# Will this change to a Trainium2 kernel pass its check?

The kernel runs 3 model parts in a row (w2v, aftf, olmo1) on the 8 cores of one Trainium2 chip. It is written with Tile and Bass and kept as a source tree under src/, which a build step joins into one file. The check builds it, runs it in the instruction-level simulator with the race detector on, and compares the outputs with a reference. The source before the change passes.

## The change

~~~diff
--- a/src/olmo1/fold.py
+++ b/src/olmo1/fold.py
@@ -24,7 +24,11 @@
         s.dve.wait(self.scaled[self.i - 1])
         s.last(s.dve, low, g, t)
         self.added.append(s.dve.tick(nc.vector.scalar_tensor_tensor(out=low[:, k, :], in0=low[:, k, :], scalar=g[:, k : k + 1], in1=t[:, :], op0=ALU.mult, op1=ALU.add)))
-def steps(K, fold, n):
+def steps(K, fold, n=None):
+    left = len(fold.todo) + 1 - fold.i
+    n = left if n is None else min(n, left)
+    if not n:
+        return
     with section(K, f"fold{fold.c}{fold.i}") as s:
         fold.into(s, None)
         for _ in range(n):
--- a/src/schedule.py
+++ b/src/schedule.py
@@ -38,7 +38,6 @@
         load.cast(K, 16, 39)
         near.weigh(K)
         qkv.run(K, 0)
-        near.flip(K)
         load.residual(K)
         qkv.run(K, 1, load.second(K) + aftf_load.early(K))
         aftf_load.vectors(K)
@@ -73,8 +72,9 @@
         project.columns(K, B)
         x1()
         gather(K, "hB_d", "hB_s")
+        near.flip(K)
         fold = olmo1_fold.Fold(K, 0)
-        olmo1_fold.steps(K, fold, 5)
+        olmo1_fold.steps(K, fold, 4)
         warm.run(K, 40)
         mix.run(K, aftf_load.late(K))
         scatter(K, "mix2_d", "mix2_s")
@@ -87,17 +87,17 @@
             project.columns(K, p)
             gather(K, p.hd, p.h)
         stores.send_stripes(K, a["y0_root"], w2v.A.stripes, a["yA"])
-        olmo1_fold.steps(K, fold, 4)
+        olmo1_fold.steps(K, fold)
         load_(K, "olmo1_1", olmo1_load.gate_up(K, "up10", "up11", "gate11"))
         mlp.run(K, B, (3,), (0, 1))
     fold = olmo1_fold.Fold(K, 1)
     with exchange.round_of(K, 5, "p2_0_d0", "p2_0_d1", "z3_d", "pB_d0", "pB_d1"):
+        olmo1_fold.steps(K, fold, 4)
         mlp.run(K, C, range(4), range(4), loads=olmo1_load.gate_up(K, "gate10") + olmo1_load.down(K, "dn00", "dn01"))
         scatter(K, "p2_0_d0", "p2_0_s0")
-        olmo1_fold.steps(K, fold, 9)
         mlp.run(K, C, downs=range(4, 8))
         scatter(K, "p2_0_d1", "p2_0_s1")
-        mlp.run(K, B, downs=(2, 3, 4))
+        mlp.run(K, B, downs=(2, 3, 4), beside=fold, every=2)
         finish.run(K, C, ("stg2", 2))
         olmo1_enter.run(K, a["y2"])
         mlp.run(K, B, downs=(5, 6))
@@ -106,8 +106,9 @@
         mlp.run(K, B, downs=(7,))
         mlp.run(K, D, range(4))
         down.residual(K)
-        olmo1_fold.steps(K, fold, 8)
-        mlp.run(K, D, downs=range(8))
+        olmo1_fold.steps(K, fold, 6)
+        mlp.run(K, D, downs=range(8), beside=fold, every=2)
+        olmo1_fold.steps(K, fold)
         z3()
         scatter(K, "pB_d0", "pB_s0")
         scatter(K, "pB_d1", "pB_s1")
@@ -116,21 +117,21 @@
     with exchange.round_of(K, 12, "p2_1_d0", "p2_1_d1", "y0_root", "y1_root", *names):
         scatter(K, "p2_1_d0", "p2_1_s0")
         scatter(K, "p2_1_d1", "p2_1_s1")
-        gateup.quarter(K, 0)
-        gateup.quarter(K, 1)
+        for q in range(4):
+            gateup.quarter(K, q)
+        for c in range(2):
+            down.part(K, c)
+            scatter(K, f"p3_d{c}", f"p3_s{c}")
         finish.run(K, B)
         stores.send_stripes(K, a["y0_root"], w2v.B.stripes, a["yB"])
-        gateup.quarter(K, 2)
-        gateup.quarter(K, 3)
+        for c in range(2, 4):
+            down.part(K, c)
+            scatter(K, f"p3_d{c}", f"p3_s{c}")
         finish.run(K, D)
         stores.send_stripes(K, a["y1_root"], ((0, 1), (256, 1)), a["y2"])
-        for c in range(5):
-            if c < 4:
-                down.part(K, c)
-                scatter(K, f"p3_d{c}", f"p3_s{c}")
-            if c:
-                down.total(K, c - 1)
-                stores.send_rows(K, a[f"y2_root{c - 1}"], a[f"y3_{c - 1}"])
+        for c in range(4):
+            down.total(K, c)
+            stores.send_rows(K, a[f"y2_root{c}"], a[f"y3_{c}"])
     stores.store(K, 0, a["y0_root"])
     stores.store(K, 1, a["y1_root"])
     for c in range(4):
--- a/src/w2v/enter.py
+++ b/src/w2v/enter.py
@@ -20,13 +20,15 @@
         full = s.pe.n
         for k in range(8):
             empty(K, s, (s.act, s.dve)[k % 2], a["h0_0"][:, k, :], a.half(k)[:, 0:BLOCK], k, (s.pe, full))
+        for e in (s.act, s.dve):
+            s.free((e, e.n), a["h0_0"])
         s.dve.wait(ready)
         s.pe.wait(s.dve.tick(norms.normalize(nc, a["xe1"][:, :], a["xe1"][:, :], sc)))
         row_columns(K, s)
         s.last(s.pe, a["ident"], a["xe1"], *(a[f"xt{t}"] for t in range(TILES)))
         s.last(s.pool, st, a["power"])
         for e in (s.act, s.dve):
-            s.last(e, a["h0_0"], a["h0_s"], a["vec1"], st, *a.pair)
+            s.last(e, a["h0_s"], a["vec1"], st, *a.pair)
 def stats(K, s, t):
     return norms.stats(s, K.nc, K.A[f"xt{t}"], K.A["st1"][:, t, :])
 def std(K, s, t0, t1, ready):
~~~

## Review

The diff moves fold steps, near.flip, the round 12 order and the release of h0_0. From the schedule hunks: which order of sections, rounds and loads surrounds the first moved calls?

~~~text
$ cat -n src/schedule.py | sed -n '1,80p'
1	from src.aftf import enter, mix, near
2	from src.aftf import groups as aftf_groups
3	from src.aftf import load as aftf_load
4	from src.aftf import plan as aftf_plan
5	from src.common import arena, consts, exchange, finish, mlp, project, stores, warm
6	from src.common.context import Kernel
7	from src.olmo1 import down, gateup
8	from src.olmo1 import enter as olmo1_enter
9	from src.olmo1 import fold as olmo1_fold
10	from src.olmo1 import load as olmo1_load
11	from src.olmo1 import plan as olmo1_plan
12	from src.w2v import attend, load, qkv
13	from src.w2v import enter as w2v_enter
14	from src.w2v import config as w2v
15	from src.w2v import plan as w2v_plan
16	from src.w2v.groups import GROUP
17	PLAN = {**consts.PLAN, **w2v_plan.PLAN, **aftf_plan.PLAN, **olmo1_plan.PLAN}
18	def run(tc, ins, outs):
19	    nc = tc.nc
20	    with nc.sbuf_tensor("arena", [128, arena.SIZE // 4], arena.F32) as slab:
21	        K = Kernel(tc, ins, outs, arena.Arena(nc, slab, PLAN))
22	        with tc.manual_schedule():
23	            stages(K)
24	def stages(K):
25	    a, load_ = K.A, K.stream.issue
26	    A, B, (C, D), P = GROUP["A"], GROUP["B"], aftf_groups.STRIPES, aftf_groups.PROJECT
27	    load_(K, "first", load.first(K))
28	    K.read_rank()
29	    load.norm_vectors(K)
30	    consts.make(K)
31	    load_(K, "heads", load.entered(K) + load.heads(K) + aftf_load.positions(K) + load.kept(K))
32	    load.other_vectors(K)
33	    with exchange.round_of(K, 6, "h0_1", "mixA_d", "mixB_d", "hA_d", "pA_d0", "pA_d1"):
34	        load.cast(K, 0, 16)
35	        w2v_enter.run(K)
36	        gather(K, "h0_1", "h0_s")
37	        load.biases(K)
38	        load.cast(K, 16, 39)
39	        near.weigh(K)
40	        qkv.run(K, 0)
41	        near.flip(K)
42	        load.residual(K)
43	        qkv.run(K, 1, load.second(K) + aftf_load.early(K))
44	        aftf_load.vectors(K)
45	        olmo1_load.vectors(K)
46	        aftf_load.biases(K)
47	        both = attend.Attend(K, (w2v.A, w2v.B))
48	        attend.steps(K, both, 12)
49	        scatter(K, "mixA_d", "mixA_s")
50	        olmo1_load.cast(K)
51	        attend.steps(K, both, 4)
52	        project.matmuls(K, A)
53	        project.norm(K, A)
54	        project.columns(K, A)
55	        gather(K, "hA_d", "hA_s")
56	        attend.steps(K, both, 4)
57	        mlp.run(K, A, range(4), loads=olmo1_load.gate_up(K, "up00", "up01", "gate00", "gate01"))
58	        mlp.run(K, A, downs=range(4))
59	        scatter(K, "pA_d0", "pA_s0")
60	        mlp.run(K, A, downs=range(4, 8))
61	        pA = scatter(K, "pA_d1", "pA_s1", later=True)
62	        attend.steps(K, both, 5)
63	        pA()
64	        scatter(K, "mixB_d", "mixB_s")
65	        aftf_load.cast(K)
66	    with exchange.round_of(K, 6, "x1_d", "hB_d", "mix2_d", "h2_d0", "h2_d1", "y0_root"):
67	        finish.run(K, A, ("stg2", 0))
68	        enter.run(K, a["yA"])
69	        project.matmuls(K, B)
70	        project.columns(K, aftf_groups.ENTER)
71	        x1 = gather(K, "x1_d", "x1_s", later=True)
72	        project.norm(K, B)
73	        project.columns(K, B)
74	        x1()
75	        gather(K, "hB_d", "hB_s")
76	        fold = olmo1_fold.Fold(K, 0)
77	        olmo1_fold.steps(K, fold, 5)
78	        warm.run(K, 40)
79	        mix.run(K, aftf_load.late(K))
80	        scatter(K, "mix2_d", "mix2_s")
~~~

Lines 33 to 80 show near.flip between the two qkv.run calls before, and fold 0 begun at 76 after gather hB. From the fold hunk: what is todo, and what does one step wait for and release?

~~~text
$ cat -n src/olmo1/fold.py | sed -n '1,60p'
1	from src.common.section import section
2	from src.common.types import ALU
3	class Fold:
4	    def __init__(self, K, c):
5	        self.K, self.c, self.i, self.scaled, self.added = K, c, 0, [], []
6	        self.todo = [(w, k) for w in ("up", "gate") for k in range(8)]
7	    def into(self, s, _):
8	        self.s = s
9	    def step(self):
10	        if self.i < len(self.todo):
11	            self.scaled.append(self.scale(*self.todo[self.i]))
12	        if 0 < self.i <= len(self.todo):
13	            self.add(*self.todo[self.i - 1])
14	        self.i += 1
15	    def scale(self, w, k):
16	        s, a, nc = self.s, self.K.A, self.K.nc
17	        high, g, t = a[f"{w}{self.c}1"], a["vec3"], a[f"ft{self.c}{self.i % 3}"]
18	        s.last(s.dve, high, g, t)
19	        s.dve.wait(*self.added[-2:-1])
20	        return s.dve.tick(nc.vector.tensor_scalar(out=t[:, :], in0=high[:, k, :], scalar1=g[:, 8 + k : 9 + k], scalar2=None, op0=ALU.mult))
21	    def add(self, w, k):
22	        s, a, nc = self.s, self.K.A, self.K.nc
23	        low, g, t = a[f"{w}{self.c}0"], a["vec3"], a[f"ft{self.c}{(self.i - 1) % 3}"]
24	        s.dve.wait(self.scaled[self.i - 1])
25	        s.last(s.dve, low, g, t)
26	        self.added.append(s.dve.tick(nc.vector.scalar_tensor_tensor(out=low[:, k, :], in0=low[:, k, :], scalar=g[:, k : k + 1], in1=t[:, :], op0=ALU.mult, op1=ALU.add)))
27	def steps(K, fold, n):
28	    with section(K, f"fold{fold.c}{fold.i}") as s:
29	        fold.into(s, None)
30	        for _ in range(n):
31	            fold.step()
~~~

The first lines of schedule.py stopped at 80, before the hunks of rounds 5 and 12. From the hunk at 87 on: which calls stand between the fold steps, the mlp.run calls and the end of the rounds?

~~~text
$ cat -n src/schedule.py | sed -n '81,150p'
81	        olmo1_fold.steps(K, fold, 8)
82	        mlp.run(K, B, (0, 1))
83	        project.matmuls(K, P)
84	        project.norm(K, P)
85	        mlp.run(K, B, (2,))
86	        for p in (C, D):
87	            project.columns(K, p)
88	            gather(K, p.hd, p.h)
89	        stores.send_stripes(K, a["y0_root"], w2v.A.stripes, a["yA"])
90	        olmo1_fold.steps(K, fold, 4)
91	        load_(K, "olmo1_1", olmo1_load.gate_up(K, "up10", "up11", "gate11"))
92	        mlp.run(K, B, (3,), (0, 1))
93	    fold = olmo1_fold.Fold(K, 1)
94	    with exchange.round_of(K, 5, "p2_0_d0", "p2_0_d1", "z3_d", "pB_d0", "pB_d1"):
95	        mlp.run(K, C, range(4), range(4), loads=olmo1_load.gate_up(K, "gate10") + olmo1_load.down(K, "dn00", "dn01"))
96	        scatter(K, "p2_0_d0", "p2_0_s0")
97	        olmo1_fold.steps(K, fold, 9)
98	        mlp.run(K, C, downs=range(4, 8))
99	        scatter(K, "p2_0_d1", "p2_0_s1")
100	        mlp.run(K, B, downs=(2, 3, 4))
101	        finish.run(K, C, ("stg2", 2))
102	        olmo1_enter.run(K, a["y2"])
103	        mlp.run(K, B, downs=(5, 6))
104	        olmo1_enter.columns(K)
105	        z3 = gather(K, "z3_d", "z3_s", later=True)
106	        mlp.run(K, B, downs=(7,))
107	        mlp.run(K, D, range(4))
108	        down.residual(K)
109	        olmo1_fold.steps(K, fold, 8)
110	        mlp.run(K, D, downs=range(8))
111	        z3()
112	        scatter(K, "pB_d0", "pB_s0")
113	        scatter(K, "pB_d1", "pB_s1")
114	    load_(K, "olmo1_2", olmo1_load.down(K, "dn10", "dn11"))
115	    names = [f"p3_d{c}" for c in range(4)] + [f"y2_root{c}" for c in range(4)]
116	    with exchange.round_of(K, 12, "p2_1_d0", "p2_1_d1", "y0_root", "y1_root", *names):
117	        scatter(K, "p2_1_d0", "p2_1_s0")
118	        scatter(K, "p2_1_d1", "p2_1_s1")
119	        gateup.quarter(K, 0)
120	        gateup.quarter(K, 1)
121	        finish.run(K, B)
122	        stores.send_stripes(K, a["y0_root"], w2v.B.stripes, a["yB"])
123	        gateup.quarter(K, 2)
124	        gateup.quarter(K, 3)
125	        finish.run(K, D)
126	        stores.send_stripes(K, a["y1_root"], ((0, 1), (256, 1)), a["y2"])
127	        for c in range(5):
128	            if c < 4:
129	                down.part(K, c)
130	                scatter(K, f"p3_d{c}", f"p3_s{c}")
131	            if c:
132	                down.total(K, c - 1)
133	                stores.send_rows(K, a[f"y2_root{c - 1}"], a[f"y3_{c - 1}"])
134	    stores.store(K, 0, a["y0_root"])
135	    stores.store(K, 1, a["y1_root"])
136	    for c in range(4):
137	        stores.store(K, 2, a[f"y2_root{c}"], 512 * c)
138	def gather(K, dst, src, later=False):
139	    return exchange.gather(K, K.A[dst][:, :, :], K.A[src][:, :, :], later)
140	def scatter(K, dst, src, later=False):
141	    return exchange.scatter(K, K.A[dst][:, :, :], K.A[src][:, :, :], later)
~~~

Fold walks 16 blocks, up first, in 17 steps; fold 0 keeps 17 (4, 8, 5), and fold 1 now starts before mlp.run of C and passes itself as beside. Line 91 loads up10, up11, gate11 and line 95 gate10. From beside in the diff: how does mlp.run call into and step, and where are its tiles released?

~~~text
$ cat -n src/common/mlp.py | sed -n '1,80p'
1	from src.common.section import section
2	from src.common.types import ACTF
3	def chunks(T):
4	    n = 8 if 8 * T <= 512 else 4
5	    return [(r, n) for r in range(0, 8, n)]
6	class Banks:
7	    def __init__(self, K, s):
8	        self.K, self.s, self.i, self.emptied = K, s, 0, []
9	    def take(self, n):
10	        self.s.pe.wait(*self.emptied[-2:-1] if self.i > 1 else ())
11	        self.i += 1
12	        return self.K.A.bank(6 + (self.i - 1) % 2)[:, 0:n]
13	    def give(self, mark):
14	        self.emptied.append(mark)
15	        return mark
16	def up(K, s, p, banks, tiles):
17	    nc, a, T = K.nc, K.A, p.T
18	    h, w, hid = a[p.hd], a[p.wup], a[p.hid]
19	    for j in tiles:
20	        for r0, nr in chunks(T):
21	            ps = banks.take(nr * T)
22	            for k in range(8):
23	                cols = h[:, r0 : r0 + nr, T * k : T * k + T]
24	                mm = nc.tensor.matmul(ps, lhsT=w[:, k, 128 * j : 128 * j + 128], rhs=cols, start=k == 0, stop=k == 7)
25	            s.act.wait(s.pe.tick(mm))
26	            b, out = a[p.vec][:, p.bup + j : p.bup + j + 1], hid[:, j, r0 * T : r0 * T + nr * T]
27	            s.last(s.pe, h, w)
28	            s.last(s.act, hid, a[p.vec], a.pair[3])
29	            banks.give(s.act.tick(nc.scalar.activation(out=out, in_=ps, func=ACTF.Gelu_apprx_tanh, bias=b)))
30	            yield
31	def down(K, s, p, banks, tiles):
32	    nc, a, T = K.nc, K.A, p.T
33	    w, hid = a[p.wdn], a[p.hid]
34	    s.pe.wait(*banks.emptied[-1:])
35	    for j in tiles:
36	        for r0, nr in chunks(T):
37	            ps = banks.take(nr * T)
38	            for k in range(4):
39	                mm = nc.tensor.matmul(ps, lhsT=w[:, k, 128 * j : 128 * j + 128], rhs=hid[:, k, r0 * T : r0 * T + nr * T], start=k == 0, stop=k == 3)
40	            e, copy = ((s.dve, nc.vector.tensor_copy), (s.act, nc.scalar.copy))[banks.i % 2]
41	            e.wait(s.pe.tick(mm))
42	            out = a[f"{p.ps}{j // 4}"]
43	            s.last(s.pe, w, hid)
44	            s.last(e, out, a.pair[3])
45	            banks.give(e.tick(copy(out[:, r0 : r0 + nr, T * (j % 4) : T * (j % 4) + T], ps.rearrange("p (s t) -> p s t", t=T))))
46	            yield
47	def run(K, p, ups=(), downs=(), beside=None, loads=(), every=1):
48	    a = K.A
49	    with section(K, f"mlp_{p.hid}_{len(ups)}{len(downs)}") as s:
50	        banks = Banks(K, s)
51	        if beside:
52	            beside.into(s, (4,))
53	        for steps in (up(K, s, p, banks, ups), down(K, s, p, banks, downs)):
54	            for _ in steps:
55	                if banks.i == 1:
56	                    K.stream.put(K, s, loads, (s.pe, 1))
57	                if beside and banks.i % every == 0:
58	                    beside.step()
~~~

Fold 1 writes ft10 to ft12 and up10 and reads up11 and vec3. From the PLAN join at schedule.py line 17 and these tiles: at which offsets do they lie, and which tiles precede them there?

~~~text
$ cat -n src/olmo1/plan.py | sed -n '1,80p'
1	from src.common.types import BF16, F32
2	KB = 1024
3	AT = {"gate00": 0, "gate01": 8, "up00": 46, "up01": 54, "gate10": 86, "gate11": 8, "up10": 16, "up11": 54}
4	SPAN = {"gate00": (2, 15), "up00": (2, 15), "gate01": (2, 8), "up01": (2, 8), "gate10": (10, 16), "up10": (11, 16), "gate11": (9, 15), "up11": (9, 15)}
5	DOWN = {"dn00": (70, 13), "dn01": (78, 13), "dn10": (165, 16), "dn11": (26, 16)}
6	PLAN = {
7	    **{n: (o * KB, (128, 8, 512), BF16, *SPAN[n]) for n, o in AT.items()},
8	    **{n: (o * KB, (128, 2, 2048), BF16, since, 17) for n, (o, since) in DOWN.items()},
9	    **{f"ft0{i}": ((16 + i) * KB, (128, 512), BF16, 6, 9) for i in range(3)},
10	    **{f"ft1{i}": ((62 + i) * KB, (128, 512), BF16, 12, 15) for i in range(3)},
11	    "z3_s": (67 * KB, (128, 8, 32), BF16, 15, 16),
12	    "z3_d": (135 * KB, (128, 8, 256), BF16, 11, 16),
13	    **{f"hid3_s{q}": ((62 + q) * KB, (128, 2, 256), BF16, 16, 17) for q in range(4)},
14	    "sg0": (193 * KB, (128, 256), F32, 16, 16),
15	    "sg1": (194 * KB, (128, 256), F32, 16, 16),
16	    "y1T": (66 * KB, (128, 256), BF16, 15, 17),
17	    **{f"p3_s{ch}": ((102, 104, 114, 116)[ch] * KB, (128, 8, 128), BF16, 17, 17) for ch in range(4)},
18	    **{f"p3_d{ch}": ((127 + 2 * ch) * KB, (128, 8, 128), BF16, 16, 17) for ch in range(4)},
19	    **{f"y3T{ch}": (67 * KB + 512 + 256 * (ch % 2), (128, 128), BF16, 17, 17) for ch in range(2)},
20	    **{f"y3T{ch}": (66 * KB + 512 + 256 * (ch % 2), (128, 128), BF16, 17, 17) for ch in (2, 3)},
21	    **{f"y3_{ch}": ((121 + ch) * KB, (32, 512), BF16, 17, 17) for ch in range(4)},
22	    "vec3": (197 * KB + 320, (128, 16), F32, 0, 15),
23	    "vec3_b": (197 * KB + 384, (128, 16), BF16, 0, 5),
24	}
~~~

mlp.run steps beside only after a bank count divisible by every and calls into(s, (4,)); plan line 10 gives ft10 to ft12 62 to 65 KB from epoch 12 on, and line 3 puts up11 at 54 KB. From section and s.last: what do entering, leaving, last, free and tick do with waits and counts?

~~~text
$ cat -n src/common/section.py | sed -n '1,80p'
1	from contextlib import contextmanager
2	ENGINES = ("tensor", "scalar", "vector", "gpsimd")
3	def whole(t):
4	    return t[tuple(slice(None) for _ in t.shape)]
5	class Clock:
6	    def __init__(self, section, engine, sem):
7	        self.section, self.engine, self.sem, self.n, self.seen = section, engine, sem, 0, {}
8	    def tick(self, step):
9	        step.then_inc(self.sem, 1)
10	        self.n += 1
11	        return self, self.n
12	    def wait(self, *marks):
13	        for clock, n in marks:
14	            if clock.section is self.section and self.seen.get(clock, 0) < n:
15	                self.seen[clock] = n
16	                self.engine.wait_ge(clock.sem, n)
17	class Section:
18	    def __init__(self, nc, sems, done):
19	        self.done, self.at_end, self.loads = done, {}, {}
20	        self.sp = Clock(self, nc.sync, None)
21	        self.clocks = [Clock(self, getattr(nc, e), sem) for e, sem in zip(ENGINES, sems)]
22	        self.pe, self.act, self.dve, self.pool = self.clocks
23	    def free(self, mark, *tensors):
24	        self.done.setdefault((mark[0].sem, mark[1]), []).extend(map(whole, tensors))
25	    def last(self, clock, *tensors):
26	        for t in tensors:
27	            self.at_end[clock, t.name] = t
28	    def close(self):
29	        for (clock, _), t in self.at_end.items():
30	            self.free((clock, clock.n), t)
31	        for c in self.clocks:
32	            if c.n:
33	                self.done.setdefault((c.sem, c.n), [])
34	@contextmanager
35	def section(K, name):
36	    done = {}
37	    with K.nc.named_scope(name), K.tc.tile_critical(name=name, done=done):
38	        s = Section(K.nc, K.sems, done)
39	        yield s
40	        s.close()
~~~

PLAN is joined from tuples, but the olmo1 plan shows no tiles that precede ft10 to ft12 at 62 to 65 KB. From that join: which tiles of the aftf plan lie where, and between which epochs?

~~~text
$ grep -rnE 'KB|F32, |BF16, [0-9*]|\bT=|GROUP =|STRIPES|Group\(' src/aftf/plan.py
2:KB = 1024
4:    "pos": (42 * KB, (128, 4, 512), BF16, 0, 9),
5:    "nearT": (156 * KB + 256, (128, 1280), BF16, 0, 10),
6:    "wq2": (22 * KB, (128, 8, 128), BF16, 0, 10),
7:    "wk2": (24 * KB, (128, 8, 128), BF16, 0, 10),
8:    "wv2": (20 * KB, (128, 8, 128), BF16, 0, 10),
9:    "wup2": (26 * KB, (128, 8, 512), BF16, 0, 14),
10:    "wdn2": (34 * KB, (128, 4, 1024), BF16, 0, 14),
11:    "wo2": (70 * KB, (128, 8, 1024), BF16, 8, 12),
12:    "x1_s": (123 * KB + 512, (128, 8, 64), BF16, 8, 10),
13:    "x1_d": (135 * KB, (128, 8, 512), BF16, 7, 10),
14:    "heT": (62 * KB, (128, 512), BF16, 10, 10),
15:    "hvT": (63 * KB, (128, 512), BF16, 10, 10),
16:    "sig": (64 * KB, (128, 512), BF16, 10, 10),
17:    "heN": (65 * KB, (128, 4, 128), BF16, 10, 10),
18:    "hvN": (66 * KB, (128, 4, 128), BF16, 10, 10),
19:    "rden": (114 * KB, (128, 512), F32, 10, 10),
20:    "mix2_s": (119 * KB, (128, 8, 64), BF16, 10, 12),
21:    "mix2_d": (120 * KB, (128, 8, 64), BF16, 10, 12),
22:    "xC": (110 * KB, (64, 1024), F32, 8, 15),
23:    "zg2": (205 * KB, (64, 1024), BF16, 8, 15),
24:    **{f"h2_s{h}": (124 * KB + 512 + 512 * h, (128, 8, 32), BF16, 12, 14) for h in range(2)},
25:    **{f"h2_d{h}": ((127 + 4 * h) * KB, (128, 8, 256), BF16, 10, 14) for h in range(2)},
26:    **{f"hid2_{h}": ((155 + 2 * h) * KB, (128, 4, 256), BF16, 14, 14) for h in range(2)},
27:    **{f"p2_{h}_s{j}": ((165 + 8 * h + 2 * j) * KB, (128, 8, 128), BF16, 14, 15) for h in range(2) for j in range(2)},
28:    **{f"p2_{h}_d{j}": ((169 + 8 * h + 2 * j) * KB, (128, 8, 128), BF16, 10, 15) for h in range(2) for j in range(2)},
29:    "y2": (42 * KB, (64, 1024), BF16, 15, 17),
30:    "bo2": (199 * KB, (64, 1024), BF16, 5, 8),
31:    "bd2": (201 * KB, (64, 1024), BF16, 5, 15),
32:    "vec2": (197 * KB + 160, (128, 40), F32, 0, 15),
33:    "vec2_b": (198 * KB, (128, 40), BF16, 0, 7),
34:    "stg2": (197 * KB + 512, (128, 3, 16), F32, 4, 15),
35:    "negmax": (198 * KB + 512, (128, 8), F32, 0, 10),
36:    "bkrow": (198 * KB + 128, (1, 128), BF16, 0, 10),
~~~

The tile tuples of the olmo1 plan do not say how sharing is enforced. From arena.Arena at schedule.py line 21: what does the arena do with offset and epochs between successive owners?

~~~text
$ cat -n src/common/arena.py | sed -n '1,80p'
1	from src.common.types import BF16, F32
2	SIZE = 207 * 1024
3	PAIRS = 4
4	def width(shape, dtype):
5	    n = 4 if dtype == F32 else 2
6	    for d in shape[1:]:
7	        n *= d
8	    return n
9	def check(plan):
10	    rows = [(o, o + width(s, t), a, b, n) for n, (o, s, t, a, b) in plan.items()]
11	    for i, (lo, hi, a, b, n) in enumerate(rows):
12	        assert hi <= SIZE and lo % 32 == 0, f"{n} ends at {hi}"
13	        for lo2, hi2, a2, b2, n2 in rows[:i]:
14	            assert hi <= lo2 or hi2 <= lo or b < a2 or b2 < a, f"{n} and {n2} share bytes in stages {max(a, a2)}..{min(b, b2)}"
15	class Arena:
16	    def __init__(self, nc, slab, plan):
17	        check(plan)
18	        base = nc.lookup_mloc(slab).addr
19	        self.t = {n: nc.alloc_sbuf_tensor_at(n, list(s), t, offset=base + o) for n, (o, s, t, _, _) in plan.items()}
20	        for name, shape in (("y0_root", [1280, 1024]), ("y1_root", [512, 1024]), *((f"y2_root{c}", [256, 512]) for c in range(4))):
21	            self.t[name] = nc.dram_tensor(name, shape, BF16)
22	        self.pair = [nc.alloc_psum_tensor(f"pair{i}", [128, 2, 512], F32) for i in range(PAIRS)]
23	    def __getitem__(self, name):
24	        return self.t[name]
25	    def bank(self, i):
26	        return self.pair[i // 2][:, i % 2, :]
27	    def half(self, i):
28	        return self.pair[i // 2][:, i % 2, :].bitcast(BF16)
~~~

The arena checks bytes by epochs typed in the plans, so the arena does not check an order moved in schedule.py; marks of another section are skipped in Clock.wait. Still open are the sources of near.flip, the readers of h0_0, and p3_s before finish.run. From the PLAN join: which w2v tiles overlap those offsets?

~~~text
$ grep -rnE 'KB, \(|nearT|"near|vec1\b.*KB|def flip|def weigh|h0_0|bank\(|a\.half\(|T=' src/w2v
src/w2v/groups.py:7:        T=g.mine, mix=f"mix{n}_d", w="wo1", x="x" + n, z="zg", h=f"h{n}_s", scratch="stg1", row="AB".index(n), vec="vec1", gain=GM, bias=BM, eps=EPS,
src/w2v/plan.py:4:    **{f"xt{t}": ((46 + 2 * t) * KB, (128, 1024), BF16, 0, 0) for t in range(5)},
src/w2v/plan.py:5:    "xe1": (56 * KB, (80, 1024), BF16, 0, 0),
src/w2v/plan.py:6:    "h0_s": (58 * KB, (128, 8, 80), BF16, 0, 1),
src/w2v/plan.py:7:    "h0_0": (0, (128, 8, 640), BF16, 0, 1),
src/w2v/plan.py:8:    "h0_1": (10 * KB, (128, 8, 640), BF16, 0, 1),
src/w2v/plan.py:9:    "wq1": (121 * KB, (128, 8, 128), BF16, 0, 1),
src/w2v/plan.py:10:    "wk1": (123 * KB, (128, 8, 128), BF16, 0, 1),
src/w2v/plan.py:11:    "wv1": (125 * KB, (128, 8, 128), BF16, 0, 1),
src/w2v/plan.py:12:    "vT": (190 * KB, (128, 640), BF16, 1, 1),
src/w2v/plan.py:13:    "qA": (135 * KB, (128, 512), BF16, 1, 6),
src/w2v/plan.py:14:    "qB": (136 * KB, (128, 768), BF16, 1, 6),
src/w2v/plan.py:16:    "v": (140 * KB, (128, 10, 128), BF16, 1, 6),
src/w2v/plan.py:22:    "wo1": (70 * KB, (128, 8, 1024), BF16, 0, 7),
src/w2v/plan.py:23:    "wup1": (86 * KB, (128, 8, 512), BF16, 0, 9),
src/w2v/plan.py:24:    "wdn1": (94 * KB, (128, 4, 1024), BF16, 0, 11),
src/w2v/plan.py:25:    "xA": (102 * KB, (64, 1024), F32, 0, 8),
src/w2v/plan.py:26:    "xB": (106 * KB, (96, 1024), F32, 0, 13),
src/w2v/plan.py:27:    "xAb": (110 * KB, (64, 1024), BF16, 0, 1),
src/w2v/plan.py:28:    "xBb": (112 * KB, (96, 1024), BF16, 0, 1),
src/w2v/plan.py:29:    "mixA_s": (114 * KB, (128, 8, 64), BF16, 2, 4),
src/w2v/plan.py:30:    "mixA_d": (115 * KB, (128, 8, 64), BF16, 0, 4),
src/w2v/plan.py:31:    "mixB_s": (116 * KB, (128, 8, 96), BF16, 3, 7),
src/w2v/plan.py:33:    "hA_s": (121 * KB, (128, 8, 64), BF16, 4, 6),
src/w2v/plan.py:34:    "hB_s": (122 * KB, (128, 8, 96), BF16, 7, 9),
src/w2v/plan.py:35:    "hA_d": (127 * KB, (128, 8, 512), BF16, 0, 6),
src/w2v/plan.py:36:    "hB_d": (143 * KB, (128, 8, 768), BF16, 7, 9),
src/w2v/plan.py:37:    "hidA": (159 * KB, (128, 4, 512), BF16, 6, 6),
src/w2v/plan.py:38:    "hidB": (159 * KB, (128, 4, 768), BF16, 9, 11),
src/w2v/plan.py:43:    "yA": (193 * KB, (64, 1024), BF16, 8, 10),
src/w2v/plan.py:44:    "yB": (195 * KB, (96, 1024), BF16, 13, 14),
src/w2v/plan.py:45:    "vec1_b": (199 * KB, (128, 40), BF16, 0, 1),
src/w2v/plan.py:46:    "vec1": (197 * KB, (128, 40), F32, 0, 13),
src/w2v/plan.py:47:    "bo1": (66 * KB, (96, 1024), BF16, 0, 1),
src/w2v/plan.py:48:    "bd1": (68 * KB, (96, 1024), BF16, 0, 13),
src/w2v/plan.py:51:    "att1": (63 * KB, (128, 20, 4), F32, 2, 6),
src/w2v/plan.py:52:    "zg": (64 * KB, (96, 1024), BF16, 4, 7),
src/w2v/enter.py:22:            empty(K, s, (s.act, s.dve)[k % 2], a["h0_0"][:, k, :], a.half(k)[:, 0:BLOCK], k, (s.pe, full))
src/w2v/enter.py:29:            s.last(e, a["h0_0"], a["h0_s"], a["vec1"], st, *a.pair)
src/w2v/enter.py:46:def flip(K, s, t, ready):
(49 lines in all)
~~~

Waits for near.flip, moved from line 41 to after gather hB in the diff, are unknown yet. From that name: what does flip read and write, in which PSUM bank, and which mark frees it?

~~~text
$ cat -n src/aftf/near.py | sed -n '1,80p'
1	from src.common.section import section
2	from src.common.types import ACTF, ALU, AX
3	def columns(r):
4	    start = (0, 512, 896, 1152)[r]
5	    return slice(start, start + 512 - 128 * r)
6	def weigh(K):
7	    nc, a = K.nc, K.A
8	    pos, m = a["pos"], a["negmax"]
9	    with section(K, "near") as s:
10	        for t in range(4):
11	            s.act.wait(s.dve.tick(nc.vector.tensor_reduce(out=m[:, t : t + 1], in_=pos[:, t, :], axis=AX.X, op=ALU.max, negate=True)))
12	            ready = s.act.tick(nc.scalar.activation(out=pos[:, t, :], in_=pos[:, t, :], func=ACTF.Exp, bias=m[:, t : t + 1], scale=1.0))
13	            diag = pos[:, t, 128 * t : 128 * t + 128]
14	            s.pool.wait(ready)
15	            s.pool.tick(nc.gpsimd.affine_select(out=diag, in_=diag, pattern=[[-1, 128]], compare_op=ALU.is_ge, fill=0.0, base=0, channel_multiplier=1))
16	        s.last(s.act, m)
17	        s.last(s.pool, pos)
18	def flip(K):
19	    nc, a = K.nc, K.A
20	    pos, nearT = a["pos"], a["nearT"]
21	    with section(K, "near_flip") as s:
22	        emptied = []
23	        for r in range(4):
24	            ps = a.half(6 + r % 2)
25	            s.pe.wait(*emptied[r - 2 : r - 1])
26	            for t in range(r, 4):
27	                step = nc.tensor.transpose(ps[:, 128 * t : 128 * t + 128], pos[:, t, 128 * r : 128 * r + 128], a["ident"][:, :])
28	            s.dve.wait(s.pe.tick(step))
29	            emptied.append(s.dve.tick(nc.vector.tensor_copy(nearT[:, columns(r)], ps[:, 128 * r : 512])))
30	        s.last(s.pe, pos, a["ident"])
31	        s.last(s.dve, nearT, a.pair[3])
~~~

Round 12 now issues p3 scatters 0 and 1 before the y0_root send, scatters 2 and 3 between it and the y1_root send, and all totals last. From exchange.round_of at schedule.py line 116: which semaphore and order does each name get?

~~~text
$ cat -n src/common/exchange.py | sed -n '1,80p'
1	from contextlib import contextmanager
2	from concourse import mybir
3	from concourse.replica_groups import get_cc_xor_peer_info
4	from src.common.section import whole
5	from src.common.types import CORES, GROUPS
6	@contextmanager
7	def round_of(K, transfers, *filled):
8	    outs = [whole(K.A[n]) for n in filled]
9	    with K.tc.collective(replica_groups=GROUPS, shared_outs=outs, sems=transfers) as cc:
10	        K.round = (cc, iter(cc.sems))
11	        yield
12	        assert next(K.round[1], None) is None, "the round has transfers left"
13	def send(K, dst, src, later, **how):
14	    cc, sems = K.round
15	    arrived = next(sems)
16	    with K.nc.named_scope("send_" + src.tensor.name):
17	        inc = cc.remote_dma_broadcast_einops(dst, src, remote_sem=arrived, **how)
18	        if later:
19	            return lambda: cc.wait_inc(arrived, inc, acquire=[dst], block_collective=True)
20	        cc.wait_inc(arrived, inc, acquire=[dst])
21	def gather(K, dst, src, later=False):
22	    flat = src if len(src.shape) == 2 else src.rearrange("p k t -> p (k t)")
23	    return send(K, dst, flat, later, repeat="R p c -> S p R c")
24	def scatter(K, dst, src, later=False):
25	    return send(K, dst, src, later, rearrange="R p S c -> S p R c")
26	def to_root(K, dst, parts):
27	    cc, sems = K.round
28	    arrived = next(sems)
29	    for place, src in parts(0):
30	        K.nc.gpsimd.dma_start(out=place, in_=src)
31	    for arm in K.tc.SwitchCoreId([mybir.EngineType.Pool], n=128):
32	        rank = arm.logical % CORES
33	        if rank:
34	            peer = get_cc_xor_peer_info(arm.logical, rank)
35	            for place, src in parts(rank):
36	                cc.remote_dma(place, src, remote_sem=arrived, pid=peer.peer_pid, routing_id=peer.peer_routing_id, dma_engine_mask=peer.peer_dma_mask)
37	        else:
38	            masks = [get_cc_xor_peer_info(arm.logical + r, r).peer_dma_mask for r in range(1, CORES)]
39	            cc.wait_entry_barrier(synchronizes=[whole(dst)])
40	            cc.wait_inc(arrived, len(parts(0)) * sum(m.bit_count() for m in masks), acquire=[whole(dst)])
~~~

Near.flip reads pos and ident and writes nearT through pair 3 with section-local waits; exchange.round_of takes the filled names whole at entry, and each transfer its own semaphore. Open from the round 12 hunk: where are partial sums placed, and which PSUM banks and tiles do down.part, down.total and finish share?

~~~text
$ grep -rnE 'f"p[^r]|"p\{|stg1|p3_|y3T|\.pair|bank\(|half\(|^def (part|total|quarter|residual)' src
src/olmo1/down.py:2:def part(K, ch):
src/olmo1/down.py:4:    out = a[f"p3_s{ch}"]
src/olmo1/down.py:7:            ps = a.bank(2 * half + ch % 2)
src/olmo1/down.py:16:            s.free(clock.tick(copy(dst, ps.rearrange("p (n s t) -> p n s t", n=2, s=8))), out, a.pair[half])
src/olmo1/down.py:17:def residual(K):
src/olmo1/down.py:19:    ps = a.half(6)[:, 0:256]
src/olmo1/down.py:26:        s.last(s.act, a["y1T"], a.pair[3])
src/olmo1/down.py:27:def total(K, ch):
src/olmo1/down.py:29:    parts, res, yT, y, ident = a[f"p3_d{ch}"], a["y1T"], a[f"y3T{ch}"], a[f"y3_{ch}"], a["ident"]
src/olmo1/down.py:31:        ps, rows = a.bank(4)[:, 0:128], a.half(6)[0:32, 0:512]
src/olmo1/down.py:42:        s.last(s.dve, y, a.pair[2], a.pair[3])
src/olmo1/gateup.py:3:def quarter(K, q, loads=()):
src/olmo1/gateup.py:9:            ps, sg = a.pair[j], a[f"sg{j}"]
src/olmo1/gateup.py:24:            s.free(done, a.pair[j], sg)
src/olmo1/plan.py:17:    **{f"p3_s{ch}": ((102, 104, 114, 116)[ch] * KB, (128, 8, 128), BF16, 17, 17) for ch in range(4)},
src/olmo1/plan.py:18:    **{f"p3_d{ch}": ((127 + 2 * ch) * KB, (128, 8, 128), BF16, 16, 17) for ch in range(4)},
src/olmo1/plan.py:19:    **{f"y3T{ch}": (67 * KB + 512 + 256 * (ch % 2), (128, 128), BF16, 17, 17) for ch in range(2)},
src/olmo1/plan.py:20:    **{f"y3T{ch}": (66 * KB + 512 + 256 * (ch % 2), (128, 128), BF16, 17, 17) for ch in (2, 3)},
src/olmo1/enter.py:19:            ps = a.half(4 + half)
src/olmo1/enter.py:25:            s.free(clock.tick(step), z3, a.pair[2])
src/schedule.py:115:    names = [f"p3_d{c}" for c in range(4)] + [f"y2_root{c}" for c in range(4)]
src/schedule.py:130:                scatter(K, f"p3_d{c}", f"p3_s{c}")
src/common/warm.py:6:            step = K.nc.tensor.matmul(K.A.bank(7)[:, 0:128], lhsT=ident[:, :], rhs=ident[:, :], start=True, stop=True)
src/common/warm.py:8:        s.last(s.pe, ident, K.A.pair[3])
src/common/arena.py:22:        self.pair = [nc.alloc_psum_tensor(f"pair{i}", [128, 2, 512], F32) for i in range(PAIRS)]
src/common/arena.py:25:    def bank(self, i):
src/common/arena.py:26:        return self.pair[i // 2][:, i % 2, :]
src/common/arena.py:27:    def half(self, i):
src/common/arena.py:28:        return self.pair[i // 2][:, i % 2, :].bitcast(BF16)
src/common/mlp.py:12:        return self.K.A.bank(6 + (self.i - 1) % 2)[:, 0:n]
src/common/mlp.py:28:            s.last(s.act, hid, a[p.vec], a.pair[3])
src/common/mlp.py:44:            s.last(e, out, a.pair[3])
src/common/project.py:11:                mm = nc.tensor.matmul(a.bank(2 * half)[0:T, :], lhsT=mix[:, r, :], rhs=w[:, r, cols], start=r == 0, stop=r == 7)
src/common/project.py:12:            s.free(s.pe.tick(mm), a.pair[half])
src/common/project.py:19:            ps, cols = a.bank(2 * half), slice(512 * half, 512 * half + 512)
src/common/project.py:27:        s.last(s.dve, z, a.pair[0], a.pair[1])
src/common/project.py:34:            ps = a.half(p.banks[half])
src/common/project.py:48:            s.last(clock, h, vec, a.pair[p.banks[half] // 2])
src/common/finish.py:8:            ps, cols = a.bank(2 * half), slice(512 * half, 512 * half + 512)
src/common/finish.py:20:        s.last(s.dve, x, y, a.pair[0], a.pair[1])
(84 lines in all)
~~~

The src grep answered for PSUM: down.part uses bank(2*half + ch % 2), down.total pairs 2 and 3, finish pairs 0 and 1, each released in its own section. The bodies of w2v enter, stream and the pB_d placement stay open.

## Verdict

1. The change splits both folds differently, moves near.flip, reorders round 12 and releases h0_0 early.
2. Fold count: fold.py lines 6 to 14 need 17 steps. Fold 0 gets 4, 8 and 5. Fold 1 gets 4, then 1 or 3 beside B (mlp.py lines 3 to 5 and 57), 6, then 4 beside D (T=32), and the remaining 2 or 0. left never goes negative; zero returns without a section.
3. Fold 1 early: its first four steps use up10 and up11, issued at line 91; gate10 is first added to in the tenth step (i = 9), after the mlp.run of C that loads it. ft10 to ft12 lie at 62 to 65 KB; heT, hvT and sig end at epoch 10. Marks of another section are skipped by Clock.wait, as at the old section boundaries; Tile's ordering between sections is likely but unread.
4. near.flip: pos (42 KB) ends at epoch 9, nearT precedes mix.run; pair 3 is released at its end.
5. Round 12: each transfer takes its own semaphore in one order on each core. p3_s0 and p3_s1 (102 to 106 KB) end where xB begins; p3_s2 begins where xC ends. Where pB_d lies is open.
6. h0_0: the w2v grep shows one write, line 22, before the new release. Whether empty ticks after it was not read, but it likely does. This weighs most, and likely holds.

Forecast: passes.

## The check

~~~text
tile_stack_w2v_aftf_olmo1.py: 37 modules, 1232 lines
Relative error of output 0 in the simulator: 3.564e-03
Relative error of output 1 in the simulator: 4.761e-03
Relative error of output 2 in the simulator: 5.818e-03
1 passed
~~~

## What the pass rests on

The check passed, with relative errors up to 5.818e-03; the open h0_0 release was not explained by that. From the new release lines in src/w2v/enter.py: which ticks do act and dve make before the release, and where does empty write and tick?

~~~text
$ cat -n src/w2v/enter.py | sed -n '1,60p'
1	from src.common import norms
2	from src.common.section import section
3	from src.common.types import ACTF, ALU
4	from src.w2v.config import BLOCK, EPS
5	from src.w2v.load import BA, GA
6	TILES, ROWS = 5, 80
7	def run(K):
8	    nc, a, st = K.nc, K.A, K.A["st1"]
9	    with section(K, "enter_w2v") as s:
10	        first = std(K, s, 0, 3, [stats(K, s, t) for t in range(3)][-1])
11	        more = [stats(K, s, t) for t in (3, 4)][-1]
12	        for t in (0, 1, 2):
13	            flip(K, s, t, normalize(K, s, t, first))
14	        second = std(K, s, 3, 5, more)
15	        rows = norms.stats(s, nc, a["xe1"], st[0:ROWS, TILES, :])
16	        for t in (3, 4):
17	            flip(K, s, t, normalize(K, s, t, second))
18	        sc = st[0:ROWS, TILES, :]
19	        ready = norms.rstd(s, nc, sc, EPS, a["power"][0:ROWS, 0:1], norms.mean_var(s, nc, sc, rows))
20	        full = s.pe.n
21	        for k in range(8):
22	            empty(K, s, (s.act, s.dve)[k % 2], a["h0_0"][:, k, :], a.half(k)[:, 0:BLOCK], k, (s.pe, full))
23	        for e in (s.act, s.dve):
24	            s.free((e, e.n), a["h0_0"])
25	        s.dve.wait(ready)
26	        s.pe.wait(s.dve.tick(norms.normalize(nc, a["xe1"][:, :], a["xe1"][:, :], sc)))
27	        row_columns(K, s)
28	        s.last(s.pe, a["ident"], a["xe1"], *(a[f"xt{t}"] for t in range(TILES)))
29	        s.last(s.pool, st, a["power"])
30	        for e in (s.act, s.dve):
31	            s.last(e, a["h0_s"], a["vec1"], st, *a.pair)
32	def stats(K, s, t):
33	    return norms.stats(s, K.nc, K.A[f"xt{t}"], K.A["st1"][:, t, :])
34	def std(K, s, t0, t1, ready):
35	    nc, st = K.nc, K.A["st1"]
36	    for t in range(t0, t1):
37	        ready = norms.mean_var(s, nc, st[:, t, :], ready)
38	    ready = norms.rstd(s, nc, st[:, t0:t1, :], EPS, K.A["power"][:, 0 : t1 - t0], ready)
39	    odd = t0 + 1 - t0 % 2
40	    return norms.shift(s, nc, st[:, odd, :], ready)
41	def normalize(K, s, t, ready):
42	    nc, x, sc = K.nc, K.A[f"xt{t}"][:, :], K.A["st1"][:, t, :]
43	    if t % 2 == 0:
44	        s.dve.wait(ready)
45	        return s.dve.tick(norms.normalize(nc, x, x, sc))
46	    s.act.wait(ready)
47	    return s.act.tick(nc.scalar.activation(out=x, in_=x, func=ACTF.Identity, bias=sc[:, 14:15], scale=sc[:, 1:2]))
48	def flip(K, s, t, ready):
49	    nc, x = K.nc, K.A[f"xt{t}"][:, :].rearrange("p (f k) -> p f k", k=8)
50	    s.pe.wait(ready)
51	    for k in range(8):
52	        step = nc.tensor.transpose(K.A.half(k)[:, 128 * t : 128 * t + 128], x[:, :, k], K.A["ident"][:, :])
53	    return s.pe.tick(step)
54	def empty(K, s, clock, out, in_, k, full):
55	    nc, vec = K.nc, K.A["vec1"]
56	    g, b = vec[:, GA + k : GA + k + 1], vec[:, BA + k : BA + k + 1]
57	    clock.wait(full)
58	    if clock is s.act:
59	        return s.act.tick(nc.scalar.activation(out=out, in_=in_, func=ACTF.Identity, bias=b, scale=g))
60	    return s.dve.tick(nc.vector.tensor_scalar(out=out, in0=in_, scalar1=g, scalar2=b, op0=ALU.mult, op1=ALU.add))
~~~

The release of h0_0 names two marks, and no line shown so far names its readers. From that tile name: which code in src reads h0_0, possibly through a formatted name?

~~~text
$ grep -rnE h0_ src
src/schedule.py:33:    with exchange.round_of(K, 6, "h0_1", "mixA_d", "mixB_d", "hA_d", "pA_d0", "pA_d1"):
src/schedule.py:36:        gather(K, "h0_1", "h0_s")
src/w2v/plan.py:6:    "h0_s": (58 * KB, (128, 8, 80), BF16, 0, 1),
src/w2v/plan.py:7:    "h0_0": (0, (128, 8, 640), BF16, 0, 1),
src/w2v/plan.py:8:    "h0_1": (10 * KB, (128, 8, 640), BF16, 0, 1),
src/w2v/enter.py:22:            empty(K, s, (s.act, s.dve)[k % 2], a["h0_0"][:, k, :], a.half(k)[:, 0:BLOCK], k, (s.pe, full))
src/w2v/enter.py:24:            s.free((e, e.n), a["h0_0"])
src/w2v/enter.py:31:            s.last(e, a["h0_s"], a["vec1"], st, *a.pair)
src/w2v/enter.py:71:            empty(K, s, clock, a["h0_s"][:, 4 * half + k, :], ps[:, ROWS * k : ROWS * k + ROWS], 4 * half + k, full)
src/w2v/qkv.py:6:    h = K.A[f"h0_{b}"]
src/w2v/qkv.py:24:        s.last(s.pe, a[f"h0_{b}"], a["wk1"], a["wq1"], a["wv1"], a["vT"], a["ident"])
~~~

Empty ticks once after each write of h0_0, so both marks follow the last writes. Line 31 keeps the PSUM pairs held until the section's end, which likely masks a premature h0_0 mark. The fold count has no such cover: 4, 8 and the remaining 5 steps complete fold 0. Does one step fewer fail?

The last olmo1_fold.steps call of fold 0 takes every step left after 4 and 8, which is 5 of 17. The old call took 4 after 5 and 8. The 17th step is the one that adds block 7 of gate01 into gate00. With the old count of 4 kept beside the new first count of 4, that block of gate00 stays unfolded. The kernel should likely build and run, and return wrong values in output 2, whose gate product uses gate00.

~~~diff
--- a/src/schedule.py
+++ b/src/schedule.py
@@ -87,7 +87,7 @@
             project.columns(K, p)
             gather(K, p.hd, p.h)
         stores.send_stripes(K, a["y0_root"], w2v.A.stripes, a["yA"])
-        olmo1_fold.steps(K, fold)
+        olmo1_fold.steps(K, fold, 4)
         load_(K, "olmo1_1", olmo1_load.gate_up(K, "up10", "up11", "gate11"))
         mlp.run(K, B, (3,), (0, 1))
     fold = olmo1_fold.Fold(K, 1)
~~~

Wrong values are likely: the kernel should build and run without a race, outputs 0 and 1 should keep relative errors 3.564e-03 and 4.761e-03, and output 2 should exceed the tolerance because block 7 of gate00 lacks its gate01 part.

~~~text
tile_stack_w2v_aftf_olmo1.py: 37 modules, 1232 lines
Relative error of output 0 in the simulator: 3.564e-03
Relative error of output 1 in the simulator: 4.761e-03
Relative error of output 2 in the simulator: 6.158e-02
E   AssertionError: relative error 6.157615e-02 > 2e-2 in output 2
E   assert 0.061576146681012696 < 0.02
1 failed
~~~

## Why

In src/olmo1/fold.py a fold has 16 blocks and needs 17 steps, because each block is added one step after it is scaled. With the change, fold 0 takes 4 and 8 steps, and its last call in src/schedule.py, now without a number, takes the 5 that remain. That kernel passed, with 5.818e-03 in output 2. With 4 in that call, block 7 of gate00 never receives its gate01 part; output 2 rose to 6.158e-02, above 2e-2, while outputs 0 and 1 kept their errors. The runs do not isolate the moved near.flip, the early release of h0_0, fold 1 beside mlp.run, or the new order of round 12. In these runs fold 0 held with 17 steps in total and gave wrong values in output 2 with 16.

Read before the verdict: src/schedule.py:1-80, src/olmo1/fold.py:1-60, src/schedule.py:81-150, src/common/mlp.py:1-80, src/olmo1/plan.py:1-80, src/common/section.py:1-80, src/common/arena.py:1-80, src/aftf/near.py:1-80, src/common/exchange.py:1-80.
